# Will this change to a Trainium2 kernel pass its check?

The kernel runs 3 model parts in a row (loftr, citri, dsdec) on the 8 cores of one Trainium2 chip. It is written with Tile and Bass and kept as a source tree under src/, which a build step joins into one file. The check builds it, runs it in the instruction-level simulator with the race detector on, and compares the outputs with a reference. The source before the change passes.

## The change

~~~diff
--- a/src/citri/plan.py
+++ b/src/citri/plan.py
@@ -21,7 +21,7 @@
         Slot("land_hsum", (128, 8, HIDDEN), BF16, c, 6432, "load", "pool"),
         Slot("mean", (128, CHUNKS), F32, c, 2784, "pool", "pool"),
         Slot("yb", (128, 1024), BF16, w, 8192, "down", "citri_out"),
-        Slot("y1", (128, 1024), BF16, w, 10240, "citri_out", "end"),
+        Slot("y1", (128, 1024), BF16, w, 10240, "citri_out", "y1_out"),
         Slot("squeezed", (128, 128), BF16, w, 12288, "pool", "own_gate"),
         Slot("mean16", (128, CHUNKS), BF16, w, 12544, "pool", "pool"),
         Slot("y0p", (128, 512), BF16, w, 12576, "conv", "citri_out"),
--- a/src/common/exchange.py
+++ b/src/common/exchange.py
@@ -25,15 +25,14 @@
             assert engines & mask == engines, "these engines do not reach the core"
             return dict(pid=address.pnc, routing_id=arm.pa.rid, dma_engine_mask=engines)
         yield rank, to
-def rows_to_first(k, sem, pairs, landings, own):
+def rows_to_first(k, sem, pairs, landings):
     links, count = k.links, WIDE.bit_count()
     for rank, to in arms(k):
-        for part, mine in pairs if rank or own else ():
+        for part, mine in pairs:
             links.remote_dma(part(rank), mine, remote_sem=links.sems[sem], local_sem=links.sems[-1], **to(0, wide=True))
-        if rank or own:
-            links.wait_inc(links.sems[-1], count * len(pairs), acquire_for_writing=[mine for _, mine in pairs])
+        links.wait_inc(links.sems[-1], count * len(pairs), acquire_for_writing=[mine for _, mine in pairs])
         if rank == 0:
-            links.wait_inc(links.sems[sem], (CORES - (not own)) * len(pairs) * count, acquire=landings)
+            links.wait_inc(links.sems[sem], CORES * len(pairs) * count, acquire=landings)
 def rows_from_first(k, sem, out, mine, last=False):
     links = k.links
     for rank, to in arms(k):
--- a/src/dsdec/cache.py
+++ b/src/dsdec/cache.py
@@ -1,6 +1,7 @@
+from src.common import warm
 from src.common.sync import wait
 from src.dsdec.config import LATC, OWN_HEADS, PASTC, ROT, SEQS
-BANK = {"dve": 6, "act": 7}
+BANK, SPIN = {"dve": 6, "act": 7}, 4
 PIECES = [(b, c) for b in range(SEQS) for c in range(0, LATC, 2)] + [(b, LATC) for b in range(0, SEQS, 2)]
 def piece(k, s, i, engine, last=(), bank=None):
     nc, (b, c) = k.nc, PIECES[i]
@@ -24,9 +25,10 @@
     for n, i in enumerate(numbers):
         engine = engines[n % len(engines)]
         last[engine] = piece(k, s, i, engine, last[engine])
+        warm.spin(k, 2, bank=SPIN)
     return last
 def touched(numbers, engines=("act", "dve")):
-    out = {"pe": {"ident"}}
+    out = {"pe": {"ident", "ones", f"b{SPIN}"}}
     for n, i in enumerate(numbers):
         (b, c), engine = PIECES[i], engines[n % len(engines)]
         out["pe"] |= {"rot" if c == LATC else f"lat{b}", f"b{BANK[engine]}"}
--- a/src/dsdec/ffn.py
+++ b/src/dsdec/ffn.py
@@ -30,7 +30,7 @@
     for c in range(CHUNKS):
         if c % 8 == 0:
             wait(nc.tensor, turned[c // 8])
-        if c == 8:
+        if c == 4:
             root = fold(k, s, squares)
         for n, w in enumerate(("w_gate", "w_upd")):
             m = nc.tensor.matmul(out[PAD * n:PAD * n + PAD, 0:HID], k["h2Td"][:, c, :], k[f"{w}{c // 8}"][:, c % 8, :],
--- a/src/dsdec/plan.py
+++ b/src/dsdec/plan.py
@@ -40,8 +40,6 @@
         Slot("land_q", (128, 8, message[0]), BF16, w, 6496, "kept", "scores"),
         Slot("q32", (128, PARTS, SEQS, 32), BF16, w, 25600, "kept", "scores"),
         Slot("p32", (128, PASTC, SEQS, 32), BF16, w, 27520, "kept", "context"),
-        *(Slot(f"land_y1_{r + 1}", (128, 1024), BF16, region, at, "kept", "end") for r, (region, at) in enumerate(
-            ((c, 3072), (c, 5120), (c, 7168), (c, 9216), (c, 19456), ("wa", 27904), (w, 13600)))),
         Slot("land_x", (128, 8, PART), BF16, c, 21504, "kept", "ffn_up"),
         Slot("land_h", (128, 8, 3 * PAD), BF16, c, 23552, "kept", "ffn_down"),
         Slot("land_y", (128, 8, PART), BF16, c, 26624, "kept", "end"),
--- a/src/dsdec/run.py
+++ b/src/dsdec/run.py
@@ -22,9 +22,11 @@
                  pool="small half") as s:
         last, gate = pool.run(k, s)
         s.early(last, "w_down0 w_down1 w_down2 w_down3")
-        m = cache.piece(k, s, 7, "act", bank=2)
-        for i in (8, 9):
+        m = ()
+        for i in (7, 8, 9):
             m = cache.piece(k, s, i, "act", m, bank=2)
+            warm.spin(k, 2, bank=5)
+        warm.spin(k, 4, bank=5)
         absorb.run(k, s, *project.run(k, s, finish.kept(k, s, gate)))
 def wait_for_queries(k):
     lists = cache.touched(range(10, 15))
@@ -36,13 +38,17 @@
         merge.residual(k, s)
         cache.pieces(k, s, range(10, 15))
 def score(k):
-    with Section(k, "dsdec_score", pe="q32 qd latT rotT new newT rotn rotnT ident b1 b2 b3",
+    with Section(k, "dsdec_score", pe="ones q32 qd latT rotT new newT rotn rotnT ident b0 b1 b2 b3",
                  act="land_q land_k junk q32 p small b2", pool="land_q qd small half",
                  dve="land_q land_k q32 small turns kc ks rotn g_c new newT rotnT dots owner spread b1 b2 b3") as s:
         ready, dense = scores.operands(k, s)
         new = fresh.normed(k, s)
-        past = scores.past(k, s, ready)
-        scores.softmax(k, s, past, scores.new(k, s, dense, fresh.turned(k, s, *new)))
+        warm.spin(k, 2, bank=0)
+        scores.past(k, s, 0, ready[0])
+        turned = fresh.turned(k, s, *new)
+        past = scores.past(k, s, 1, ready[1])
+        scores.softmax(k, s, past, scores.new(k, s, dense, turned))
+        warm.spin(k, 6, bank=0)
 def attend(k):
     with Section(k, "dsdec_context", pe=f"p spread spreadT p32 new ctx ident {LATS} b0 b4 b5 b6",
                  act="spreadT primed half b5", dve="p32 ctx small msg_c b0 b4 b6") as s:
--- a/src/dsdec/scores.py
+++ b/src/dsdec/scores.py
@@ -13,16 +13,15 @@
     odd = s.act(nc.scalar.copy(q32[:, 1, :, :, 16:32], halves[:, 1]))
     dense = s.pool(nc.gpsimd.tensor_copy(k["qd"][:, :, :].rearrange("p c (j x) -> p c j x", x=16), land.rearrange("p x c j -> p c j x")))
     return (even, odd), dense
-def past(k, s, ready):
+def past(k, s, t, ready):
     nc, out = k.nc, k.bank(PAST)[0:ROWS, :]
-    for t in range(2):
-        wait(nc.tensor, ready[t])
-        for c in range(PARTS):
-            for g in range(SEQS // 2):
-                j = 2 * g + t
-                cache = k["rotT"][:, j, :] if c == LATC else k["latT"][:, j, c, :]
-                m = nc.tensor.matmul(out[32 * g:32 * g + 32, :], part(k, "q32", c)[:, j, :], cache, start=t + c == 0,
-                                     stop=t == 1 and c == PARTS - 1, skip_group_check=True)
+    wait(nc.tensor, ready)
+    for c in range(PARTS):
+        for g in range(SEQS // 2):
+            j = 2 * g + t
+            cache = k["rotT"][:, j, :] if c == LATC else k["latT"][:, j, c, :]
+            m = nc.tensor.matmul(out[32 * g:32 * g + 32, :], part(k, "q32", c)[:, j, :], cache, start=t + c == 0,
+                                 stop=t == 1 and c == PARTS - 1, skip_group_check=True)
     return s.pe(m)
 def new(k, s, *ready):
     nc, new = k.nc, k.bank(NEW)[0:ROWS, 0:SEQS]
--- a/src/loftr/run.py
+++ b/src/loftr/run.py
@@ -31,15 +31,14 @@
                  dve="sx inv mixa mixb mixT stats statsb stat_a stat_b x2na x2nb vecs h2T x2a x2b ident taps diag_a xT_lo edges "
                      "cstats cstat un hTc vecs2 b0 b1 b2 b3 b4 b5 b6 b7",
                  pool="stat_a stat_b cstat half xT_lo xT_hi x48s") as s:
-        warm.spin(k, 3, bank=6)
         state_in = state.run(k, s)
         warm.prime(k, s, ACT.Gelu_apprx_tanh)
         pieces = []
         def piece(*numbers, bank=None):
             for i in numbers:
                 pieces.append(cache.piece(k, s, i, "act", pieces[-1] if pieces else (), bank))
-        mixed = mix.run(k, s, state_in, lambda *read: (attn_out.start(k, *state_in, *read), piece(4)))
-        h2, x2 = attn_out.run(k, s, mixed, lambda: (warm.spin(k, 4, bank=6), piece(5)))
+        mixed = mix.run(k, s, state_in, lambda *read: (attn_out.start(k, *state_in, *read), piece(4), warm.spin(k, 2, bank=1)))
+        h2, x2 = attn_out.run(k, s, mixed, lambda: (warm.spin(k, 3, bank=6), piece(5), warm.spin(k, 3, bank=6)))
         hidden = mlp.up(k, s, h2)
         taps.by_dve(k, s, 0)
         diag = taps.by_dve(k, s, 1)
@@ -58,7 +57,9 @@
         conv.convolve(k, s, 2, high)
         last = conv.convolve(k, s, 3)
         s.early(last, "diag_b")
+        warm.spin(k, 3, bank=4)
         piece(6, bank=5)
+        warm.spin(k, 3, bank=4)
         conv.turned(k, s, *conv.normed(k, s, first, last))
         for mark in (turned, y["b", 1]):
             s.early(mark, "y0a y0b")
--- a/src/schedule.py
+++ b/src/schedule.py
@@ -35,13 +35,13 @@
 def run(k):
     with k.tc.manual_schedule():
         k.stream = Stream(k)
-        k.rows0, k.tail0 = (k.nc.dram_tensor(name, [8, rows, 512], BF16)[:, :, :] for name, rows in (("y0_rows", 128), ("y0_tail", 32)))
-        k.rows1 = [k[f"land_y1_{r}"] for r in range(1, 8)]
+        k.rows0, k.tail0, k.rows1 = (k.nc.dram_tensor(name, [8, rows, cols], BF16)[:, :, :] for name, rows, cols in (
+            ("y0_rows", 128, 512), ("y0_tail", 32, 512), ("y1_rows", 128, 1024)))
         landings = [k[n][:] for n in ("land_state", "land_hsum", "x48", "y48")] + [k.rows0, k.tail0]
         with open_links(k, landings, 5) as k.links:
             first_layers(k)
         landings = [k[n][:] for n in ("land_q", "land_k", "land_c", "land_m", "land_x", "land_h", "land_y")]
-        with open_links(k, landings + [rows[:] for rows in k.rows1], 8) as k.links:
+        with open_links(k, landings + [k.rows1], 8) as k.links:
             last_layer(k)
 def first_layers(k):
     loads(k)
@@ -58,9 +58,11 @@
     dsdec.turn_cache(k, "cache_a", range(0, 4))
     loftr.middle(k)
     rows_from_first(k, 2, k["x48"][:, :, :].rearrange("p c t -> p (c t)"), k["x48s"][:, :, :].rearrange("p c t -> p (c t)"))
-    rows_to_first(k, 4, [(lambda r: k.rows0[r], k["y0a"][:, :]), (lambda r: k.tail0[r], k["y0b"][0:32, :])], [k.rows0, k.tail0], True)
+    rows_to_first(k, 4, [(lambda r: k.rows0[r], k["y0a"][:, :]), (lambda r: k.tail0[r], k["y0b"][0:32, :])], [k.rows0, k.tail0])
     for odd in range(2):
         k.nc.scalar.dma_start(out=k["y0p"][64 * odd:64 * odd + 64, :], in_=k["y0a"][odd::2, :])
+    store(k, k.outs[0][0:1024, :], k.rows0.rearrange("r p f -> (r p) f"))
+    store(k, k.outs[0][1024:1280, :], k.tail0.rearrange("r p f -> (r p) f"))
     k.stream.run("stream_query", citri_load.scale(k) + dsdec_load.early(k))
     citri.hidden(k)
     gather(k, 1, k["land_hsum"][:, :, :], k["hsum"][:, :])
@@ -77,11 +79,9 @@
     scatter(k, 1, k["land_k"][:, :, :], k["kvs"][:, :], "R (S j) f -> S j R f")
     dsdec.wait_for_queries(k)
     citri.own_rows(k)
-    rows_to_first(k, 7, [(lambda r: k.rows1[r - 1][:, :], k["y1"][:, :])], [rows[:] for rows in k.rows1], False)
+    rows_to_first(k, 7, [(lambda r: k.rows1[r, 0::2, :], k["y1"][0:64, :]), (lambda r: k.rows1[r, 1::2, :], k["y1"][64:128, :])], [k.rows1])
     k.stream.pause("land_q")
     k.stream.run("stream_last", dsdec_load.late(k) + dsdec_load.last(k))
-    store(k, k.outs[0][0:1024, :], k.rows0.rearrange("r p f -> (r p) f"))
-    store(k, k.outs[0][1024:1280, :], k.tail0.rearrange("r p f -> (r p) f"))
     dsdec.score(k)
     dsdec.attend(k)
     scatter(k, 2, k["land_c"][:, :, :], k["msg_c"][:, :, :])
@@ -90,7 +90,8 @@
     dsdec.out(k)
     gather(k, 4, k["land_x"][:, :, :], k["x2s16"][:, :])
     k.stream.pause("land_x")
-    store_y1(k)
+    for r in range(0, 8, 2):
+        store(k, k.outs[1][128 * r:128 * r + 256, :], k.rows1[r:r + 2].rearrange("r p f -> (r p) f"))
     dsdec.ffn_up(k)
     gather(k, 5, k["land_h"][:, :, :], k["hidTd"][:, :, :].rearrange("p m t -> p (m t)"))
     dsdec.ffn_down(k)
@@ -98,9 +99,4 @@
     out = k.outs[2][:, :].rearrange("t (r h c) -> h t r c", r=8, h=2)
     for half, engine in enumerate((k.nc.sync, k.nc.scalar)):
         engine.dma_start(out=out[half], in_=k["land_y"][64 * half:64 * half + 48, :, :])
-def store_y1(k):
-    out = k.outs[1][:, :].rearrange("(r i t) f -> r t i f", r=8, t=2)
-    for r, rows in enumerate([k["y1"], *k.rows1]):
-        for odd in range(2):
-            store(k, out[r, odd], rows[64 * odd:64 * odd + 64, :])
 
~~~

## Review

The change reorders stores, moves y1 rows to DRAM, and adds warm.spin matmuls. Open hazards: banks 0, 1, 4, 5, 6 shared by spins, moved stores on sync, strided DRAM landing, fold position. What does warm.spin write and depend on?

~~~text
$ cat -n src/common/warm.py | sed -n '1,40p'
1	from src.common.names import F32
2	def spin(k, count, bank=7):
3	    one = k["ones"][:, 0:1]
4	    for _ in range(count):
5	        k.nc.tensor.matmul(k.bank(bank), one.to_broadcast([128, 128]), one.to_broadcast([128, 512]), start=True, stop=True)
6	def prime(k, s, func):
7	    assert k["half"].dtype == F32
8	    return s.act(k.nc.scalar.activation(k["primed"][:, :], k["half"][:, :], func))
~~~

warm.spin writes the whole named bank with start and stop and holds no wait. The change spins in dsdec/cache.py on bank 4 after each piece; which bank does a piece write and which wait guards its reuse?

~~~text
$ cat -n src/dsdec/cache.py | sed -n '1,60p'
1	from src.common.sync import wait
2	from src.dsdec.config import LATC, OWN_HEADS, PASTC, ROT, SEQS
3	BANK = {"dve": 6, "act": 7}
4	PIECES = [(b, c) for b in range(SEQS) for c in range(0, LATC, 2)] + [(b, LATC) for b in range(0, SEQS, 2)]
5	def piece(k, s, i, engine, last=(), bank=None):
6	    nc, (b, c) = k.nc, PIECES[i]
7	    rows = ROT if c == LATC else 128
8	    ps = k.bank16(bank or BANK[engine])[0:rows, :].rearrange("p (x s e) -> p x s e", x=2, s=PASTC)
9	    wait(nc.tensor, *last)
10	    for x in range(2):
11	        for n in range(PASTC):
12	            source = k["rot"][:, b + x, n, :] if c == LATC else k[f"lat{b}"][:, n, 128 * (c + x):128 * (c + x) + 128]
13	            m = nc.tensor.transpose(ps[:, x, n, :], source, k["ident"][:, :])
14	    m = s.pe(m)
15	    out = k["rotT"][:, b:b + 2, :] if c == LATC else k["latT"][:, b, c:c + 2, :]
16	    ps = ps.rearrange("p x s e -> p x (s e)")
17	    if engine == "act":
18	        wait(nc.scalar, m)
19	        return (s.act(nc.scalar.copy(out, ps)),)
20	    wait(nc.vector, m)
21	    return (s.dve(nc.vector.tensor_copy(out, ps)),)
22	def pieces(k, s, numbers, engines=("act", "dve")):
23	    last = dict.fromkeys(engines, ())
24	    for n, i in enumerate(numbers):
25	        engine = engines[n % len(engines)]
26	        last[engine] = piece(k, s, i, engine, last[engine])
27	    return last
28	def touched(numbers, engines=("act", "dve")):
29	    out = {"pe": {"ident"}}
30	    for n, i in enumerate(numbers):
31	        (b, c), engine = PIECES[i], engines[n % len(engines)]
32	        out["pe"] |= {"rot" if c == LATC else f"lat{b}", f"b{BANK[engine]}"}
33	        out.setdefault(engine, set()).update({"rotT" if c == LATC else "latT", f"b{BANK[engine]}"})
34	    return {engine: " ".join(sorted(names)) for engine, names in out.items()}
35	def keys_up(k, s):
36	    nc, marks = k.nc, []
37	    for h in range(OWN_HEADS):
38	        ps = k.bank16(BANK["act"] - h)[:, 0:512]
39	        for c in range(LATC):
40	            m = nc.tensor.transpose(ps[:, 128 * c:128 * c + 128], k["w_uk"][:, c, h, :], k["ident"][:, :])
41	        marks.append(s.pe(m))
42	    wait(nc.scalar, marks[1])
43	    s.act(nc.scalar.copy(k["ukT"][:, 0, :], k.bank16(BANK["act"])[:, 0:512]))
44	    wait(nc.vector, marks[1])
45	    s.dve(nc.vector.tensor_copy(k["ukT"][:, 1, :], k.bank16(BANK["act"] - 1)[:, 0:512]))
~~~

A piece has PE wait on the marks passed as last; in pieces that is the same engine's previous eviction, and nothing for its first piece. The fold moves from c equal to 8 to c equal to 4 in dsdec/ffn.py. What must have run before squares is met, and on which engine order does it depend?

~~~text
$ cat -n src/dsdec/ffn.py | sed -n '1,65p'
1	from src.common import norms
2	from src.common.names import ACT, ALU
3	from src.common.sync import wait
4	from src.common.vectors import of
5	from src.dsdec.config import CHUNKS, EPS, HID, PAD, PART, PIECES, WIDTH
6	TURN, GATED, FOLD, HIDDEN, OUT = (3, 4), 5, 6, 2, 1
7	def factor(k, s):
8	    nc, small = k.nc, k["small"]
9	    m = s.act(nc.scalar.activation(k["junk"][:, :], k["land_x"][:, :, :].rearrange("p r c -> p (r c)"), ACT.Square,
10	                                   accum_out=small[:, 0:1]))
11	    return m
12	def fold(k, s, ready):
13	    nc, small, out = k.nc, k["small"], k.bank(FOLD)[:, 0:1]
14	    wait(nc.tensor, ready)
15	    wait(nc.vector, s.pe(nc.tensor.matmul(out, k["fold"][:, :], small[:, 0:1], start=True, stop=True)))
16	    m = s.dve(nc.vector.tensor_scalar(small[:, 2:3], out, 1.0 / WIDTH, EPS, ALU.mult, ALU.add))
17	    return norms.root(k, s, small[:, 3:4], small[:, 2:3], k["half"][:, :], m)
18	def up(k, s):
19	    nc, v, turned = k.nc, k.nc.vector, []
20	    squares = factor(k, s)
21	    for half, bank in enumerate(TURN):
22	        ps = k.bank16(bank)[:, 0:512].rearrange("p (c t) -> p c t", t=PAD)
23	        for q in range(4):
24	            m = nc.tensor.transpose(ps[:, 2 * q:2 * q + 2, :].rearrange("p c t -> p (c t)"), k["land_x"][:, 4 * half + q, :],
25	                                    k["ident"][:, :])
26	        wait(v, s.pe(m))
27	        gain = of(k, "dsdec_g_m", 8 * half, 8).unsqueeze(2).to_broadcast([128, 8, PAD])
28	        turned.append(s.dve(v.tensor_tensor(k["h2Td"][:, 8 * half:8 * half + 8, :], ps, gain, ALU.mult)))
29	    out = k.bank(GATED)
30	    for c in range(CHUNKS):
31	        if c % 8 == 0:
32	            wait(nc.tensor, turned[c // 8])
33	        if c == 8:
34	            root = fold(k, s, squares)
35	        for n, w in enumerate(("w_gate", "w_upd")):
36	            m = nc.tensor.matmul(out[PAD * n:PAD * n + PAD, 0:HID], k["h2Td"][:, c, :], k[f"{w}{c // 8}"][:, c % 8, :],
37	                                 start=c == 0, stop=c == CHUNKS - 1, skip_group_check=True)
38	    m = s.pe(m)
39	    wait(nc.scalar, m, root)
40	    low, high = slice(0, PAD), slice(PAD, 2 * PAD)
41	    g = s.act(nc.scalar.activation(k["gated"][high, :], out[low, 0:HID], ACT.Silu, scale=k["small"][low, 3:4]))
42	    wait(v, g)
43	    m = s.dve(v.scalar_tensor_tensor(k["hidd"][:, :], out[high, 0:HID], k["small"][high, 3:4], k["gated"][high, :],
44	                                     ALU.mult, ALU.mult))
45	    ps, at = k.bank16(HIDDEN)[:, 0:3 * PAD].rearrange("p (m t) -> p m t", m=3), 0
46	    wait(nc.tensor, m)
47	    for n, size in enumerate(PIECES):
48	        m = nc.tensor.transpose(ps[0:size, n, :], k["hidd"][:, at:at + size], k["ident"][0:PAD, 0:PAD])
49	        at += size
50	    wait(v, s.pe(m))
51	    s.dve(v.tensor_copy(k["hidTd"][:, 0:2, :], ps[:, 0:2, :]))
52	    s.dve(v.tensor_copy(k["hidTd"][0:PIECES[2], 2, :], ps[0:PIECES[2], 2, :]))
53	def down(k, s):
54	    nc = k.nc
55	    out = k.bank(OUT)[:, 0:PART]
56	    for r in range(8):
57	        for n, size in enumerate(PIECES):
58	            for half in range(2):
59	                m = nc.tensor.matmul(out[PAD * half:PAD * half + PAD, :], k["land_h"][0:size, r, PAD * n:PAD * n + PAD],
60	                                     k["w_downd"][0:size, r, n, PART * half:PART * half + PART], start=r + n == 0,
61	                                     stop=r == 7 and n == 2, skip_group_check=True)
62	    wait(nc.vector, s.pe(m))
63	    s.dve(nc.vector.tensor_tensor(k["ys"][:, :], out, k["x2s"][:, :], ALU.add))
~~~

ffn.fold waits on squares, which act makes from land_x alone, so c equal to 4 meets the same mark in bank 6 as before. The loftr spins move to banks 1, 6 and 4 in loftr/run.py. Which sections and banks does that file declare around lines 25 to 70?

~~~text
$ cat -n src/loftr/run.py | sed -n '1,75p'
1	from src.citri import conv, taps
2	from src.common import vectors, warm
3	from src.common.names import ACT
4	from src.common.sync import Section
5	from src.dsdec import cache
6	from src.loftr import attn_out, handover, keys, mix, mlp, norm_in, query, state
7	def front(k):
8	    with Section(k, "loftr_front",
9	                 pe="ones vec_rows tap_rows xna xnb hT ident pick bias w_k w_v ka kb vxa vxb b0 b1 b2 b3 b4 b5 b6 b7",
10	                 act="primed half hT vecs kma kea kmb keb vxa part b1 b4",
11	                 dve="xa xb stats statsb stat_a stat_b xna xnb vecs hT kma kmb kea keb ka kb vxb part b0 b2 b3 b5 b7",
12	                 pool="stat_a stat_b half") as s:
13	        warm.prime(k, s, ACT.Exp)
14	        warm.spin(k, 8, bank=6)
15	        early = vectors.turn(k, s, vectors.FIRST, "vec_rows", "vecs", 7)
16	        warm.spin(k, 6, bank=6)
17	        s.early(vectors.turn(k, s, vectors.TAPS, "tap_rows", "taps", 7, early), "taps")
18	        keys.biases(k)
19	        warm.spin(k, 4, bank=6)
20	        ready = norm_in.run(k, s, early)
21	        warm.spin(k, 2, bank=6)
22	        keys.run(k, s, ready)
23	def queries(k):
24	    with Section(k, "loftr_query", pe="hT w_q b2 b3", act="qm qe", dve="vecs b_q1 qm qe qT b2 b3") as s:
25	        query.run(k, s)
26	def middle(k):
27	    with Section(k, "loftr_middle",
28	                 pe="land_state ident sx qT mixa mixb mixT xa xb pick bias x2na x2nb h2T hidT xT_lo xT_hi un lat2 lat3 ones vec_rows2 "
29	                    "b0 b1 b2 b3 b4 b5 b6 b7",
30	                 act="primed half sx mixT x2a x2b vecs h2T hidT xT_hi edges cstat un hTc vecs2 latT b0 b1 b2 b3 b4 b5 b6 b7",
31	                 dve="sx inv mixa mixb mixT stats statsb stat_a stat_b x2na x2nb vecs h2T x2a x2b ident taps diag_a xT_lo edges "
32	                     "cstats cstat un hTc vecs2 b0 b1 b2 b3 b4 b5 b6 b7",
33	                 pool="stat_a stat_b cstat half xT_lo xT_hi x48s") as s:
34	        warm.spin(k, 3, bank=6)
35	        state_in = state.run(k, s)
36	        warm.prime(k, s, ACT.Gelu_apprx_tanh)
37	        pieces = []
38	        def piece(*numbers, bank=None):
39	            for i in numbers:
40	                pieces.append(cache.piece(k, s, i, "act", pieces[-1] if pieces else (), bank))
41	        mixed = mix.run(k, s, state_in, lambda *read: (attn_out.start(k, *state_in, *read), piece(4)))
42	        h2, x2 = attn_out.run(k, s, mixed, lambda: (warm.spin(k, 4, bank=6), piece(5)))
43	        hidden = mlp.up(k, s, h2)
44	        taps.by_dve(k, s, 0)
45	        diag = taps.by_dve(k, s, 1)
46	        mlp.biases(k, x2)
47	        vectors.turn(k, s, vectors.SECOND, "vec_rows2", "vecs2", 3, hidden[3])
48	        y = {("a", 0): mlp.down(k, s, "a", 0, hidden), ("b", 0): mlp.down(k, s, "b", 0), ("a", 1): mlp.down(k, s, "a", 1)}
49	        _, low = handover.run(k, s, 0, y["a", 0], y["b", 0])
50	        y["b", 1] = mlp.down(k, s, "b", 1)
51	        s.early(("pe", s.count["pe"]), "w_o w_mup w_mdown")
52	        conv.convolve(k, s, 0, low, diag)
53	        turned, high = handover.run(k, s, 1, y["a", 1], y["b", 1])
54	        for half, ready in enumerate((low, high)):
55	            handover.kept(k, s, half, ready)
56	        first = conv.convolve(k, s, 1)
57	        s.early(first, "diag_a")
58	        conv.convolve(k, s, 2, high)
59	        last = conv.convolve(k, s, 3)
60	        s.early(last, "diag_b")
61	        piece(6, bank=5)
62	        conv.turned(k, s, *conv.normed(k, s, first, last))
63	        for mark in (turned, y["b", 1]):
64	            s.early(mark, "y0a y0b")
~~~

loftr_middle lists all banks and ones. The spin on bank 1 goes into the callback of mix.run, so which banks does mix.py hold when the callback runs?

~~~text
$ cat -n src/loftr/mix.py | sed -n '1,80p'
1	from src.common.names import ALU
2	from src.common.sync import wait
3	from src.loftr.config import CHUNKS, HEAD, ROWS, SIDE, TOKENS
4	TILES = {"a": (0, ROWS, (0, 1)), "b": (ROWS, SIDE, (2, 3))}
5	DEN, TURN = 5, (6, 0)
6	def denominators(k, s, ready):
7	    nc, v, marks = k.nc, k.nc.vector, {}
8	    wait(nc.tensor, *ready)
9	    for n, (t, (first, rows, _)) in enumerate(TILES.items()):
10	        for c in range(CHUNKS):
11	            m = nc.tensor.matmul(k.bank(DEN)[0:rows, 8 * n + 2 * c:8 * n + 2 * c + 2], k["qT"][:, c, first:first + rows],
12	                                 k["sx"][:, c, HEAD::HEAD + 1], start=True, stop=True)
13	        marks[t] = s.pe(m)
14	    wait(v, marks["b"])
15	    for n, (t, (_, rows, _)) in enumerate(TILES.items()):
16	        marks[t] = s.dve(v.tensor_scalar(k["inv"][0:rows, n, :], k.bank(DEN)[0:rows, 8 * n:8 * n + 8], 1e-6, None, ALU.add))
17	    for n, (t, (_, rows, _)) in enumerate(TILES.items()):
18	        wait(v, marks[t])
19	        marks[t] = s.dve(v.reciprocal(k["inv"][0:rows, n, :], k["inv"][0:rows, n, :]))
20	    return marks
21	def run(k, s, ready, meanwhile):
22	    nc, v, done = k.nc, k.nc.vector, {}
23	    inverse = denominators(k, s, ready)
24	    for t, (first, rows, banks) in TILES.items():
25	        for c in range(CHUNKS):
26	            m = nc.tensor.matmul(k.bank(banks[c // 2])[0:rows, 130 * (c % 2):130 * (c % 2) + 130], k["qT"][:, c, first:first + rows],
27	                                 k["sx"][:, c, :], start=True, stop=True)
28	            if c % 2:
29	                done[t, c // 2] = s.pe(m)
30	    for half in range(2):
31	        for n, (t, (_, rows, banks)) in enumerate(TILES.items()):
32	            num = k.bank(banks[half])[0:rows, 0:260].rearrange("p (h n) -> p h n", n=HEAD + 1)[:, :, 0:HEAD]
33	            inv = k["inv"][0:rows, n, 4 * half:4 * half + 4].unsqueeze(2).to_broadcast([rows, 4, HEAD])
34	            wait(v, done[t, half], inverse[t])
35	            out = k["mix" + t][0:rows, 256 * half:256 * half + 256].rearrange("p (h n) -> p h n", n=HEAD)
36	            done[t, half] = s.dve(v.tensor_tensor(out, num, inv, ALU.mult))
37	    meanwhile(inverse["a"], inverse["b"])
38	    marks = []
39	    for half, bank in enumerate(TURN):
40	        ps = k.bank16(bank)[:, 0:2 * TOKENS].rearrange("p (c t) -> p c t", c=2)
41	        wait(nc.tensor, done["a", half], done["b", half])
42	        for c in range(2):
43	            cols = slice(256 * half + 128 * c, 256 * half + 128 * c + 128)
44	            nc.tensor.transpose(ps[:, c, 0:ROWS], k["mixa"][:, cols], k["ident"][:, :])
45	            m = nc.tensor.transpose(ps[:, c, ROWS:TOKENS], k["mixb"][0:SIDE, cols], k["ident"][0:SIDE, 0:SIDE])
46	        m, out = s.pe(m), k["mixT"][:, 2 * half:2 * half + 2, :]
47	        wait(nc.scalar if half else v, m)
48	        marks.append(s.act(nc.scalar.copy(out, ps)) if half else s.dve(v.tensor_copy(out, ps)))
49	    return marks
~~~

Bank 1 may also belong to attn_out.start, and bank 6 to the callback of attn_out.run. Which banks does attn_out.py write and read, and in which order?

~~~text
$ cat -n src/loftr/attn_out.py | sed -n '1,70p'
1	from src.common.sync import wait
2	from src.common.vectors import add_bias
3	from src.loftr import norm_in
4	from src.loftr.config import CHUNKS, ROWS, SIDE
5	TILES = {"a": (0, ROWS), "b": (ROWS, SIDE)}
6	BANKS = {"a": 4, "b": 5}
7	def start(k, *ready):
8	    nc = k.nc
9	    wait(nc.tensor, *ready)
10	    for t, (_, rows) in TILES.items():
11	        out = k.bank(BANKS[t])[0:rows, :]
12	        add_bias(k, out, "loftr_b_o", rows=rows)
13	        nc.tensor.matmul(out, k["ident"][0:rows, 0:rows], k["x" + t][0:rows, :], start=False, stop=False)
14	def run(k, s, mixed, meanwhile):
15	    nc, done = k.nc, {}
16	    for t, (first, rows) in TILES.items():
17	        out = k.bank(BANKS[t])[0:rows, :]
18	        for c in range(CHUNKS):
19	            if t == "a" and c % 2 == 0:
20	                wait(nc.tensor, mixed[c // 2])
21	            m = nc.tensor.matmul(out, k["mixT"][:, c, first:first + rows], k["w_o"][:, c, :], start=False, stop=c == CHUNKS - 1)
22	        done[t] = s.pe(m)
23	    a, b = norm_in.normed(k, s, k.bank(BANKS["a"]), k.bank(BANKS["b"])[0:SIDE, :], k["x2na"][:, :], k["x2nb"][0:SIDE, :],
24	                          (done["a"],), (done["b"],))
25	    meanwhile()
26	    h2 = norm_in.turned(k, s, k["x2na"], k["x2nb"], k["h2T"], "loftr_g_m", "loftr_b_m", (0, 1), a, b)
27	    for t, ready in (("a", a), ("b", b)):
28	        rows = TILES[t][1]
29	        wait(nc.scalar, ready)
30	        m = s.act(nc.scalar.copy(k["x2" + t][0:rows, :], k.bank(BANKS[t])[0:rows, :]))
31	    return h2, m
~~~

In mix.py, DVE reads bank 1 at lines 32 to 36, attn_out.start waits at line 9 on the state_in and inverse marks but not on done, and the new spin rewrites bank 1 before line 41 waits. How does the race detector judge unordered accesses?

~~~text
$ grep -rnE '[Rr]ace.?detect|happens.before|vector clock|detect_race' docs
(library or docs, not printed)
~~~

docs/trainium-docs/memories/02-psum.md line 206 orders PSUM by bank and quadrant. Bank 4 before piece 6 and bank 1 at the mix callback depend on the loftr banks. Which lines of src/loftr name a bank or wait on tensor?

~~~text
$ grep -rnE 'bank\(|bank16\(|BANK|TURN|wait\(nc.tensor|wait\(k.nc.tensor|^[A-Z_, ]+ = ' src/loftr
src/loftr/mix.py:4:TILES = {"a": (0, ROWS, (0, 1)), "b": (ROWS, SIDE, (2, 3))}
src/loftr/mix.py:5:DEN, TURN = 5, (6, 0)
src/loftr/mix.py:8:    wait(nc.tensor, *ready)
src/loftr/mix.py:11:            m = nc.tensor.matmul(k.bank(DEN)[0:rows, 8 * n + 2 * c:8 * n + 2 * c + 2], k["qT"][:, c, first:first + rows],
src/loftr/mix.py:16:        marks[t] = s.dve(v.tensor_scalar(k["inv"][0:rows, n, :], k.bank(DEN)[0:rows, 8 * n:8 * n + 8], 1e-6, None, ALU.add))
src/loftr/mix.py:26:            m = nc.tensor.matmul(k.bank(banks[c // 2])[0:rows, 130 * (c % 2):130 * (c % 2) + 130], k["qT"][:, c, first:first + rows],
src/loftr/mix.py:32:            num = k.bank(banks[half])[0:rows, 0:260].rearrange("p (h n) -> p h n", n=HEAD + 1)[:, :, 0:HEAD]
src/loftr/mix.py:39:    for half, bank in enumerate(TURN):
src/loftr/mix.py:40:        ps = k.bank16(bank)[:, 0:2 * TOKENS].rearrange("p (c t) -> p c t", c=2)
src/loftr/mix.py:41:        wait(nc.tensor, done["a", half], done["b", half])
src/loftr/handover.py:4:BANKS = (2, 3)
src/loftr/handover.py:8:    ps = k.bank16(BANKS[half])[:, 0:512].rearrange("p (c t) -> p c t", c=2)
src/loftr/handover.py:9:    wait(nc.tensor, *ready)
src/loftr/query.py:9:    out = [k.bank(b)[:, 0:2 * TOKENS].rearrange("p (c t) -> p c t", c=2) for b in (2, 3)]
src/loftr/config.py:1:ROWS, TAIL, HALO = 128, 32, 5
src/loftr/config.py:2:SIDE = TAIL + 2 * HALO
src/loftr/config.py:3:TOKENS = ROWS + SIDE
src/loftr/config.py:4:OWN = ROWS + TAIL
src/loftr/config.py:5:WIDTH, CHUNKS = 512, 4
src/loftr/config.py:6:HEADS, HEAD = 8, 64
src/loftr/config.py:7:HIDDEN = 8
src/loftr/config.py:8:LAND = CHUNKS * (HEAD + 1)
src/loftr/config.py:9:EPS = 1e-5
src/loftr/norm_in.py:13:    views = [k.bank16(bank)[:, 0:2 * TOKENS].rearrange("p (c t) -> p c t", c=2) for bank in banks]
src/loftr/norm_in.py:14:    wait(nc.tensor, ready_a)
src/loftr/norm_in.py:17:    wait(nc.tensor, ready_b)
src/loftr/mlp.py:6:UP = (2, 3, 6, 0)
src/loftr/mlp.py:7:DOWN = {("a", 0): 1, ("b", 0): 4, ("a", 1): 5, ("b", 1): 7}
src/loftr/mlp.py:10:    wait(nc.tensor, *ready)
src/loftr/mlp.py:12:        out = k.bank(UP[i // 2])[:, 0:2 * TOKENS].rearrange("p (c t) -> p c t", c=2)
src/loftr/mlp.py:23:    wait(k.nc.tensor, *ready)
src/loftr/mlp.py:26:        add_bias(k, k.bank(bank)[0:rows, 0:256], "loftr_b_mdown", rows=rows, cols=slice(256 * half, 256 * half + 256))
src/loftr/mlp.py:29:    out, cols = k.bank(DOWN[t, half])[0:rows, 0:256], slice(256 * half, 256 * half + 256)
src/loftr/mlp.py:31:        wait(nc.tensor, *hidden[i:i + 1])
src/loftr/state.py:3:BANK = 4
src/loftr/state.py:6:    out = k.bank(BANK)[:, 0:LAND]
src/loftr/attn_out.py:5:TILES = {"a": (0, ROWS), "b": (ROWS, SIDE)}
src/loftr/attn_out.py:6:BANKS = {"a": 4, "b": 5}
src/loftr/attn_out.py:9:    wait(nc.tensor, *ready)
src/loftr/attn_out.py:11:        out = k.bank(BANKS[t])[0:rows, :]
(57 lines in all)
~~~

mlp.py lines 6 and 7 put y b 0 in bank 4, and state.py uses bank 4. Bank 4 spins follow handover, so which engine reads bank 4 there and what do its marks cover?

~~~text
$ cat -n src/loftr/handover.py | sed -n '1,50p'
1	from src.common.names import ACT, ALU
2	from src.common.sync import wait
3	from src.loftr.config import HALO, ROWS, SIDE, TAIL
4	BANKS = (2, 3)
5	def run(k, s, half, *ready):
6	    nc, xT = k.nc, k["xT_hi" if half else "xT_lo"]
7	    left, right = ROWS + TAIL, ROWS + TAIL + HALO
8	    ps = k.bank16(BANKS[half])[:, 0:512].rearrange("p (c t) -> p c t", c=2)
9	    wait(nc.tensor, *ready)
10	    for c in range(2):
11	        cols = slice(128 * (2 * half + c), 128 * (2 * half + c) + 128)
12	        nc.tensor.transpose(ps[:, c, 0:ROWS], k["y0a"][:, cols], k["ident"][:, :])
13	        m = nc.tensor.transpose(ps[:, c, ROWS:ROWS + SIDE], k["y0b"][0:SIDE, cols], k["ident"][0:SIDE, 0:SIDE])
14	    turned = s.pe(m)
15	    moves = ((xT[:, :, HALO:HALO + ROWS], ps[:, :, 0:ROWS], 1.0),
16	             (xT[:, :, 0:HALO], ps[:, :, left:left + HALO], k["edges"][:, 0:1]),
17	             (xT[:, :, HALO + ROWS:], ps[:, :, right:right + HALO], k["edges"][:, 1:2]))
18	    wait(nc.scalar if half else nc.vector, turned)
19	    for out, source, keep in moves:
20	        if half:
21	            m = s.act(nc.scalar.activation(out, source, ACT.Copy, scale=keep))
22	        else:
23	            m = s.dve(nc.vector.tensor_scalar(out, source, keep, None, ALU.mult))
24	    return turned, m
25	def kept(k, s, half, ready):
26	    wait(k.nc.gpsimd, ready)
27	    x = k["xT_hi" if half else "xT_lo"][:, :, HALO + 1:HALO + 97:2]
28	    return s.pool(k.nc.gpsimd.tensor_copy(k["x48s"][:, 2 * half:2 * half + 2, :], x))
~~~

The bank 1 case needs add_bias and its waits, since attn_out.start calls it before the spin. Does add_bias in src/common/vectors.py wait on tensor for DVE?

~~~text
$ grep -rnE 'def |wait|matmul' src/common/vectors.py
3:from src.common.sync import wait
12:def slots():
24:def of(k, name, i=0, count=1):
32:def add_bias(k, out, name, i=0, rows=128, cols=slice(0, 512)):
34:    return k.nc.tensor.matmul(out, k["pick"][:, r % 4, 0:rows], k[table(r)][:, cols], start=True, stop=False)
35:def table(r):
37:def rows(k, slot, names):
44:def bias_rows(k, which):
47:def taps(k):
49:def turn(k, s, rows, source, out, bank, *ready):
51:    wait(nc.tensor, *ready)
52:    wait(nc.vector, s.pe(nc.tensor.transpose(turned[:, 0:rows], k[source][0:rows, :], k["ident"][0:rows, 0:rows])))
~~~

add_bias has no wait. What exactly do the lines around line 206 of docs/trainium-docs/memories/02-psum.md say of a matmul against a read by another engine?

~~~text
$ cat -n docs/trainium-docs/memories/02-psum.md | sed -n '185,212p'
(library or docs, not printed)
~~~

Line 206 of 02-psum.md demands ordering. What evicts bank 4 in mlp.down, and does the returned mark cover it?

~~~text
$ cat -n src/loftr/mlp.py | sed -n '8,55p'
8	def up(k, s, ready):
9	    nc, marks = k.nc, []
10	    wait(nc.tensor, *ready)
11	    for i in range(HIDDEN):
12	        out = k.bank(UP[i // 2])[:, 0:2 * TOKENS].rearrange("p (c t) -> p c t", c=2)
13	        for j in range(CHUNKS):
14	            m = nc.tensor.matmul(out[:, i % 2, :], k["w_mup"][:, j, 128 * i:128 * i + 128], k["h2T"][:, j, :], start=j == 0,
15	                                 stop=j == CHUNKS - 1, skip_group_check=True)
16	        if i % 2:
17	            wait(nc.scalar, s.pe(m))
18	            for h in (i - 1, i):
19	                marks.append(s.act(nc.scalar.activation(k["hidT"][:, h, :], out[:, h % 2, :], ACT.Gelu_apprx_tanh,
20	                                                        bias=of(k, "loftr_b_mup", h))))
21	    return marks
22	def biases(k, *ready):
23	    wait(k.nc.tensor, *ready)
24	    for (t, half), bank in DOWN.items():
25	        rows = TILES[t][1]
26	        add_bias(k, k.bank(bank)[0:rows, 0:256], "loftr_b_mdown", rows=rows, cols=slice(256 * half, 256 * half + 256))
27	def down(k, s, t, half, hidden=()):
28	    nc, (first, rows) = k.nc, TILES[t]
29	    out, cols = k.bank(DOWN[t, half])[0:rows, 0:256], slice(256 * half, 256 * half + 256)
30	    for i in range(HIDDEN):
31	        wait(nc.tensor, *hidden[i:i + 1])
32	        m = nc.tensor.matmul(out, k["hidT"][:, i, first:first + rows], k["w_mdown"][:, i, cols], start=False,
33	                             stop=i == HIDDEN - 1)
34	    wait(nc.vector, s.pe(m))
35	    return s.dve(nc.vector.tensor_tensor(k["y0" + t][0:rows, cols], out, k["x2" + t][0:rows, cols], ALU.add))
~~~

mlp.py lines 34 and 35 show that DVE reads bank 4 in mlp.down and returns that mark, and handover.py line 9 waits for it on tensor, so bank 4 is closed. The bank 1 spin in mix.run is left unordered with DVE.

## Verdict

1. The change moves y1 rows to DRAM, moves stores, shortens y1, moves a fold and adds spins. warm.spin rewrites a whole bank with no wait (warm.py 2-5).
2. Bank 1, loftr_middle: mix.py 24-29 fills bank 1 with tile a, half 1; DVE reads it at lines 32-36. Before the change, the callback wrote no bank 1, and PE waited at line 41 on done ahead of the transposes. The callback at line 37 comes earlier: attn_out.start waits on the inverse marks (attn_out.py 9), which DVE sets before those reads; add_bias has no wait, and piece 4 has an empty last (cache.py 9). The spin on bank 1 then follows, with nothing ordering it after the DVE read. 02-psum.md line 206 says that the detector reports such a pair. This likely fires.
3. Bank 6 in attn_out.run follows the waits on mixed (attn_out.py 20). Bank 4 at piece 6 follows the DVE mark of mlp.down (mlp.py 34-35, handover.py 9). Banks 6 and 4 are closed.
4. Fold at c equal to 4 waits on squares, made from land_x alone (ffn.py 9, 14). The fold is closed.
5. Split past keeps both ready waits; bank 0 is added to the PE list in dsdec_score.
6. Open: strided DRAM targets in remote_dma, the spins on banks 5 and 4 in dsdec/run.py and dsdec/cache.py, and moved stores on sync. They weigh less than step 2.

Forecast: data race.

## The check

~~~text
tile_stack_loftr_citri_dsdec.py: 47 modules, 1681 lines
E   concourse.bass_interp.WorkerRaceCondition: Worker process crashed during simulation: 1 (exit code 1), 2 (exit code 1), 3 (exit code 1), 4 (exit code 1), 5 (exit code 1), 6 (exit code 1), 7 (exit code 1), 8 (exit code 1)
E   Worker 1 raised bass_rust.PsumBankConflict: PSUM bank conflict (core 0): PE WRITE(bank1) and the earlier DVE READ(bank1) both use PSUM bank 1, partitions 0-31, and nothing orders them: the earlier instruction is DVE instruction #40 and engine PE is only synchronized with DVE instructions through #37. Two engines may not access one 2048-byte PSUM bank within the same 32-partition quadrant at the same time, reads included and whether or not their bytes overlap (here partitions 0-127 on DVE and 0-127 on PE): the bank is one single-ported RAM per partition and the hardware does not arbitrate. On trn2 the NEFF runs to completion and NRT reports TRAINIUM_NC_ERROR_TYPE_PSUM_COLLISION (NRT_EXEC_COMPLETED_WITH_ERR, code 1004), a colliding read can return corrupted data and a colliding Activation or DVE write is mostly dropped; measured for every pairing of a PE write, an Activation read or write and a DVE read or write in one block, clean across quadrants and across banks. Order the two with a semaphore wait, or put them on different banks. (neuron-cc's scheduler fences such pairs, in a p
E   Prior Instruction I-676 : DVE TensorTensor wait:S[line_dve]>=34 out=[dt.bfloat16@timed_kernel/mixa_133_set+256:[[512, 128], [1, 256]]] in=[dt.float32@bank1_set:[[512, 128], [65, 4], [1, 64]], dt.float32@timed_kernel/inv_135_set+4:[[16, 128], [1, 4], [0, 64]]] op=AluOpType.mult  update:S[line_dve]++1 layer=timed_kernel
E   Current Instruction I-698 :  PE Matmult out=[dt.float32@bank1_set:[[512, 128], [1, 512]]] in=[dt.bfloat16@timed_kernel/ones_102_set:[[2, 128], [0, 512]], dt.bfloat16@timed_kernel/ones_102_set:[[2, 128], [0, 128]]] start_tensor_calc=True stop_tensor_calc=True tile_size=(128, 128) tile_position=(0, 0)  layer=timed_kernel
E   Prior READ AP: PhysicalAccessPattern(ap=[[512, 128], [65, 4], [1, 64]], offset=0, dtype=dt.float32, dynamic_ap_info=None, memref='bank1', memsetref='bank1_set', shape_register=None, bass_ap=None)
E   Current WRITE AP: PhysicalAccessPattern(ap=[[512, 128], [1, 512]], offset=0, dtype=dt.float32, dynamic_ap_info=None, memref='bank1', memsetref='bank1_set', shape_register=None, bass_ap=None)
E   Prior Instruction Traceback:
E     File "test_sim_stack_loftr_citri_dsdec.py", line 1161, in test_tile_stack_loftr_citri_dsdec
E       _rtest()
E     File "test_sim_stack_loftr_citri_dsdec.py", line 867, in test_tile_stack_loftr_citri_dsdec
E       _ret = tile_stack_loftr_citri_dsdec_kernel(tc, ins, outs)
E     File "src/main.py:18, in tile_stack_loftr_citri_dsdec_kernel
E       schedule__run(common_kernel__Kernel(tc, ins, outs, schedule__slots(), schedule__ORDER))
E     File "src/schedule.py:42, in schedule__run
E       schedule__first_layers(k)
E     File "src/schedule.py:59, in schedule__first_layers
E       loftr_run__middle(k)
E     File "src/loftr/run.py:40, in loftr_run__middle
E       mixed = loftr_mix__run(k, s, state_in, lambda *read: (loftr_attn_out__start(k, *state_in, *read), piece(4), common_warm__spin(k, 2, bank=1)))
E     File "src/loftr/mix.py:36, in loftr_mix__run
E       done[t, half] = s.dve(v.tensor_tensor(out, num, inv, common_names__ALU.mult))
E   Current Instruction Traceback:
E     File "test_sim_stack_loftr_citri_dsdec.py", line 1161, in test_tile_stack_loftr_citri_dsdec
E       _rtest()
E     File "test_sim_stack_loftr_citri_dsdec.py", line 867, in test_tile_stack_loftr_citri_dsdec
E       _ret = tile_stack_loftr_citri_dsdec_kernel(tc, ins, outs)
E     File "src/main.py:18, in tile_stack_loftr_citri_dsdec_kernel
E       schedule__run(common_kernel__Kernel(tc, ins, outs, schedule__slots(), schedule__ORDER))
E     File "src/schedule.py:42, in schedule__run
E       schedule__first_layers(k)
E     File "src/schedule.py:59, in schedule__first_layers
E       loftr_run__middle(k)
E     File "src/loftr/run.py:40, in loftr_run__middle
E       mixed = loftr_mix__run(k, s, state_in, lambda *read: (loftr_attn_out__start(k, *state_in, *read), piece(4), common_warm__spin(k, 2, bank=1)))
E     File "src/loftr/mix.py:37, in loftr_mix__run
E       meanwhile(inverse["a"], inverse["b"])
E     File "src/loftr/run.py:40, in <lambda>
E       mixed = loftr_mix__run(k, s, state_in, lambda *read: (loftr_attn_out__start(k, *state_in, *read), piece(4), common_warm__spin(k, 2, bank=1)))
E     File "src/common/warm.py:5, in common_warm__spin
E       k.nc.tensor.matmul(k.bank(bank), one.to_broadcast([128, 128]), one.to_broadcast([128, 512]), start=True, stop=True)
E   (The other workers' errors are in this exception's `raised`, and on stderr.)
1 failed
~~~

## Finding the cause

The check answered that the bank 1 spin is unordered with DVE: it names instruction 40 against a PE sync through 37. Does moving that spin to bank 6, which mix.py lines 44 and 45 have not yet filled at the callback, clear the message, and does anything else stand behind it?

The message is a PsumBankConflict on bank 1: a PE matmul from warm.spin (src/common/warm.py line 5) against the DVE multiply at src/loftr/mix.py line 36. The change put warm.spin(k, 2, bank=1) in the callback at src/loftr/run.py line 40. mix.run calls it at line 37, after DVE was given the four multiplies, the third of which reads bank 1 for tile a, half 1. PE's waits in between are those of attn_out.start on the state_in and inverse marks, and the DVE sets the inverse marks before the multiplies; the message says that PE is synchronized through DVE instruction 37 and the reader is 40. The wait on the multiplies comes at mix.py line 41, after the spin. In loftr_middle, bank 6 is first written at mix.py line 44, later on PE.

~~~diff
--- a/src/loftr/run.py
+++ b/src/loftr/run.py
@@ -37,7 +37,7 @@
         def piece(*numbers, bank=None):
             for i in numbers:
                 pieces.append(cache.piece(k, s, i, "act", pieces[-1] if pieces else (), bank))
-        mixed = mix.run(k, s, state_in, lambda *read: (attn_out.start(k, *state_in, *read), piece(4), warm.spin(k, 2, bank=1)))
+        mixed = mix.run(k, s, state_in, lambda *read: (attn_out.start(k, *state_in, *read), piece(4), warm.spin(k, 2, bank=6)))
         h2, x2 = attn_out.run(k, s, mixed, lambda: (warm.spin(k, 3, bank=6), piece(5), warm.spin(k, 3, bank=6)))
         hidden = mlp.up(k, s, h2)
         taps.by_dve(k, s, 0)
~~~

The bank 1 conflict should go, since the spin now writes bank 6 ahead of the transposes on the same engine. The check likely passes; the strided DRAM targets of y1 and the spins whose neighbours were not read remain the open risks.

~~~text
tile_stack_loftr_citri_dsdec.py: 47 modules, 1681 lines
Relative error of output 0 in the simulator: 2.714e-03
Relative error of output 1 in the simulator: 3.326e-03
Relative error of output 2 in the simulator: 4.614e-03
1 passed
~~~

## Why

In the changed src/loftr/run.py, line 40, the callback of mix.run ends with warm.spin on bank 1. At src/loftr/mix.py line 36 DVE multiplies out of the banks, bank 1 holding tile a, half 1; line 37 runs the callback, and PE waits for those multiplies only at line 41. Inside the callback attn_out.start waits on the state_in and inverse marks, and DVE sets the inverse marks before the multiplies. The run reported PsumBankConflict: PE was synchronized through DVE instruction 37, while the bank 1 read was instruction 40. Moving that spin to bank 6 was the single edit, and the check then passed.

In these runs, a PE write to bank 1 ahead of the wait for its DVE read failed, while the same spin on bank 6, not written earlier in that section, held.

Read before the verdict: src/common/warm.py:1-40, src/dsdec/cache.py:1-60, src/dsdec/ffn.py:1-65, src/loftr/run.py:1-75, src/loftr/mix.py:1-80, src/loftr/attn_out.py:1-70, src/loftr/handover.py:1-50, docs/trainium-docs/memories/02-psum.md:185-212, src/loftr/mlp.py:8-55.
